# Will this change to a Trainium2 kernel pass its check?

The kernel runs 3 model parts in a row (gemma1b, dsv2, olmo1) on the 8 cores of one Trainium2 chip. It is written with Tile and Bass and kept as a source tree under src/, which a build step joins into one file. The check builds it, runs it in the instruction-level simulator with the race detector on, and compares the outputs with a reference. The source before the change passes.

## The change

~~~diff
--- a/src/common/ffn.py
+++ b/src/common/ffn.py
@@ -33,6 +33,24 @@
         if i + ring >= len(tiles) and (not split or len(tiles) <= ring):
             s.free(dve, counts[-1], bank, *[second] * bool(wide))
     return counts
+def lift_waiting(nc, s, tiles, depth, gate, up, moving, place, columns):
+    for i in tiles:
+        bank, at = place(i)
+        for w, first in ((gate, at), (up, at + columns)):
+            for k in range(depth):
+                last = nc.tensor.matmul(bank[: w(i, k).shape[-1], first : first + columns], w(i, k), moving(k), start=k == 0, stop=k == depth - 1)
+    return s.pe.up(last)
+def leave_waiting(nc, s, groups, columns, act_fn, act, hidden):
+    ring, counts = act.shape[1], []
+    for j, (bank, tiles, rows) in enumerate(groups):
+        n = len(tiles)
+        got = bank[:rows, : 2 * columns * n].rearrange("p (i w c) -> p i w c", i=n, w=2)
+        lit = act[:rows, j % ring, : columns * n].rearrange("p (i c) -> p i c", i=n)
+        if j >= ring:
+            nc.scalar.wait_ge(s.dve.sem, counts[j - ring])
+        nc.vector.wait_ge(s.act.sem, s.act.up(nc.scalar.activation(lit, got[:, :, 0, :], act_fn)))
+        counts.append(s.dve.up(nc.vector.tensor_tensor(hidden(tiles)[:rows], lit, got[:, :, 1, :], ALU.mult)))
+        s.free(s.dve, counts[-1], bank)
 def lower(nc, s, banks, outs, depth, down, hidden, ready, out, columns, view, halves=None, between=None, beside=None, sent=()):
     pe, sc, dve = s.pe, s.act, s.dve
     ring, freed, last_of = len(banks), [], {}
--- a/src/dsv2/keys.py
+++ b/src/dsv2/keys.py
@@ -2,15 +2,15 @@
 from src.dsv2.config import LATENT_TILES as L
 def rotary(env, m):
     nc, c, b = env.nc, env.c, env.banks
-    with env.lanes.section("dsv2.rotary", [m.latall, m.lv, m.kr, m.kt, c.turn32, c.cos2, c.sin2, b[4]]) as s:
+    with env.lanes.section("dsv2.rotary", [m.latall, m.lv, m.kr, m.kt, c.turn32, c.cos2, c.sin2, b[1]]) as s:
         pe, dve, pool = s.pe, s.dve, s.pool
         raw = m.latall[:, :, L, :]
-        swapped = pe.up(nc.tensor.matmul(b[4][:, :256], c.turn32[:, :], raw, start=True, stop=True))
+        swapped = pe.up(nc.tensor.matmul(b[1][:, :256], c.turn32[:, :], raw, start=True, stop=True))
         wide, order = (lambda ap: ap.rearrange("p (c j) -> p c j", c=8)), (lambda ap: ap.rearrange("p (j c) -> p c j", c=8))
         with_cos = pool.up(nc.gpsimd.tensor_tensor(wide(m.kt[:, 0, :]), raw, order(c.cos2[:]), ALU.mult))
         s.free(pool, pool.up(nc.gpsimd.tensor_copy(m.lv[:].rearrange("p k (c j) -> p c k j", c=8), m.latall[:, :, :L, :])), m.lv)
         nc.vector.wait_ge(pe.sem, swapped)
-        t = dve.up(nc.vector.tensor_tensor(wide(m.kt[:, 1, :]), wide(b[4][:, :256]), order(c.sin2[:]), ALU.mult))
+        t = dve.up(nc.vector.tensor_tensor(wide(m.kt[:, 1, :]), wide(b[1][:, :256]), order(c.sin2[:]), ALU.mult))
         nc.vector.wait_ge(dve.sem, t)
         nc.vector.wait_ge(pool.sem, with_cos)
         for h in range(2):
@@ -19,7 +19,7 @@
 def prepare(env, m):
     env.nc.gpsimd.memset(m.kr[:], 0.0)
 def run(env, m):
-    nc, b = env.nc, [env.banks[i] for i in (5, 6, 7, 4)]
+    nc, b = env.nc, [env.banks[i] for i in (2, 4, 5, 6)]
     with env.lanes.section("dsv2.keys", [m.latall, m.lv, m.lift, m.kn, m.v, *b]) as s:
         pe, act = s.pe, s.act
         for h in range(2):
--- a/src/dsv2/queries.py
+++ b/src/dsv2/queries.py
@@ -2,13 +2,14 @@
 from src.common.consts import ACT, ALU
 from src.dsv2.config import GEMMA_TILES as G, SCALE, TILES
 ORDER = (2, 0, 1)
+BANK = {2: 3, 0: 5, 1: 6}
 def products(env, m):
     nc, b = env.nc, env.banks
-    with env.lanes.section("dsv2.queries", [m.yall, m.wq, m.wqr, *b[:3]]) as s:
+    with env.lanes.section("dsv2.queries", [m.yall, m.wq, m.wqr, *(b[i] for i in BANK.values())]) as s:
         for n in ORDER:
             for k in range(G):
                 w = m.wqr[:, k, :] if n == 2 else m.wq[:, k, 192 * n : 192 * n + 128]
-                last = nc.tensor.matmul(b[n][:, :256], w, m.yall[:, :, k, :], start=k == 0, stop=k == G - 1)
+                last = nc.tensor.matmul(b[BANK[n]][:, :256], w, m.yall[:, :, k, :], start=k == 0, stop=k == G - 1)
             s.pe.up(last)
 def squares(env, m):
     with env.lanes.section("dsv2.squares", [m.yall, m.sqall]) as s:
@@ -22,20 +23,20 @@
     return s.pe.up(last)
 def turn(env, m):
     nc, c, b = env.nc, env.c, env.banks
-    uses = [m.q, m.t, m.sqall, m.rsq, c.turn32, c.cos2, c.sin2, c.weights2, c.eps, *b[:4], b[7]]
+    uses = [m.q, m.t, m.sqall, m.rsq, c.turn32, c.cos2, c.sin2, c.weights2, c.eps, b[0], *(b[i] for i in BANK.values()), b[7]]
     with env.lanes.section("dsv2.turn", uses) as s:
         pe, act, dve, pool = s.pe, s.act, s.dve, s.pool
         wide, order = (lambda ap: ap.rearrange("p (c j) -> p c j", c=8)), (lambda ap: ap.rearrange("p (j c) -> p c j", c=8))
-        got = act.up(nc.scalar.activation(m.q[:, 2, :], b[2][:, :256], ACT.Copy, scale=SCALE))
+        got = act.up(nc.scalar.activation(m.q[:, 2, :], b[BANK[2]][:, :256], ACT.Copy, scale=SCALE))
         sums = _roots(env, s, m, b[7])
         nc.tensor.wait_ge(act.sem, got)
-        swapped = pe.up(nc.tensor.matmul(b[3][:, :256], c.turn32[:, :], m.q[:, 2, :], start=True, stop=True))
+        swapped = pe.up(nc.tensor.matmul(b[0][:, :256], c.turn32[:, :], m.q[:, 2, :], start=True, stop=True))
         nc.gpsimd.wait_ge(act.sem, got)
         with_cos = pool.up(nc.gpsimd.tensor_tensor(wide(m.t[:, 0, :]), wide(m.q[:, 2, :]), order(c.cos2[:]), ALU.mult))
         nc.vector.wait_ge(pe.sem, swapped)
-        t = dve.up(nc.vector.tensor_tensor(wide(m.t[:, 1, :]), wide(b[3][:, :256]), order(c.sin2[:]), ALU.mult))
+        t = dve.up(nc.vector.tensor_tensor(wide(m.t[:, 1, :]), wide(b[0][:, :256]), order(c.sin2[:]), ALU.mult))
         for n in (0, 1):
-            act.up(nc.scalar.activation(m.q[:, n, :], b[n][:, :256], ACT.Copy, scale=SCALE))
+            act.up(nc.scalar.activation(m.q[:, n, :], b[BANK[n]][:, :256], ACT.Copy, scale=SCALE))
         root = norms.root(nc, s, m.rsq[:], b[7][:, 0:2], c.eps[:, 4:5], (pe, sums), scale=1.0 / 2048)
         nc.vector.wait_ge(dve.sem, t)
         nc.vector.wait_ge(pool.sem, with_cos)
--- a/src/gemma1b/ffn.py
+++ b/src/gemma1b/ffn.py
@@ -4,12 +4,14 @@
 TILES_ROWS = [(i, rows) for i, (_, rows) in enumerate(HIDDEN_TILES)]
 AT = [at for at, _ in HIDDEN_TILES]
 ROWS = [rows for _, rows in HIDDEN_TILES]
+MORE = 8 * (OWN - FIRST)
+WAIT = {0: (0, 1), 1: (2, 3), 2: (4, 5), 4: (6,)}
+def _weights(m):
+    gate = lambda i, k: m.gate[:, k, AT[i] : AT[i] + ROWS[i]]
+    return gate, lambda i, k: m.up0[:, k, AT[i] : AT[i] + ROWS[i]] if k < LATE else m.up1[:, k - LATE, AT[i] : AT[i] + ROWS[i]]
 def _lift(nc, s, m, banks, tiles, hid, moving, columns, between=None):
     return ffn.lift(
-        nc, s, banks, tiles, TILES,
-        lambda i, k: m.gate[:, k, AT[i] : AT[i] + ROWS[i]],
-        lambda i, k: m.up0[:, k, AT[i] : AT[i] + ROWS[i]] if k < LATE else m.up1[:, k - LATE, AT[i] : AT[i] + ROWS[i]],
-        moving,
+        nc, s, banks, tiles, TILES, *_weights(m), moving,
         ACT.Gelu_apprx_tanh, lambda i: m.act[:, i, :], lambda i: hid[: ROWS[i], i, :], columns, between=between,
     )
 def _lower(nc, s, m, banks, outs, hid, out, ready, columns, halves=None, between=None):
@@ -28,12 +30,17 @@
         ready = _lift(nc, s, m, b[0:3], TILES_ROWS, m.hida, lambda k: m.hall[:, :, k, :], 8 * FIRST, between=lambda i: early(s, i))
         out = ffn.in_halves(SPLIT, m.parta0, m.parta1)
         _lower(nc, s, m, b[3:7], range(TILES), m.hida, out, ready, 8 * FIRST, (SPLIT, m.parta0, m.parta1), lambda i: late(s, i))
-def lift_piece(env, m, first, last, banks=(0, 1, 2)):
-    nc, lanes, b = env.nc, env.lanes, [env.banks[i] for i in banks]
-    with lanes.section("gemma.lift", [m.hallc, m.gate, m.up0, m.up1, m.act, m.hidb, *b[: min(3, last - first)]]) as s:
-        _lift(nc, s, m, b[0:3], TILES_ROWS[first:last], m.hidb, lambda k: m.hallc[:, :, k, :], 8 * (OWN - FIRST))
+def lift_waiting(env, m, *tiles):
+    place = {i: (env.banks[b], 2 * MORE * j) for b, group in WAIT.items() for j, i in enumerate(group)}
+    banks = {id(place[i][0]): place[i][0] for i in tiles}.values()
+    with env.lanes.section("gemma.lift", [m.hallc, m.gate, m.up0, m.up1, *banks]) as s:
+        ffn.lift_waiting(env.nc, s, tiles, TILES, *_weights(m), lambda k: m.hallc[:, :, k, :], place.get, MORE)
+def leave_waiting(env, m):
+    groups = [(env.banks[b], tiles, ROWS[tiles[-1]]) for b, tiles in WAIT.items()]
+    with env.lanes.section("gemma.leave", [m.act, m.hidb, *(bank for bank, _, _ in groups)]) as s:
+        ffn.leave_waiting(env.nc, s, groups, MORE, ACT.Gelu_apprx_tanh, m.act, lambda tiles: m.hidb[:, tiles[0] : tiles[-1] + 1, :])
 def lower_piece(env, m, first, last):
     nc, lanes, b = env.nc, env.lanes, env.banks
     with lanes.section("gemma.lower", [m.hidb, (m.down0, m.down1)[first // SPLIT], (m.down0, m.down1)[(last - 1) // SPLIT], m.partb, *b[3 : 3 + min(3, last - first)]]) as s:
-        _lower(nc, s, m, b[3:6], range(first, last), m.hidb, lambda n: m.partb[:, :, n, :], (), 8 * (OWN - FIRST))
+        _lower(nc, s, m, b[3:6], range(first, last), m.hidb, lambda n: m.partb[:, :, n, :], (), MORE)
 
--- a/src/gemma1b/fold.py
+++ b/src/gemma1b/fold.py
@@ -1,28 +1,25 @@
 from src.common import ffn, norms
 from src.common.consts import ALU, gain
 from src.gemma1b.config import FIRST, OWN, SPLIT, TILES
-def run(env, m, second, out):
-    start(env, m, second)
-    finish(env, m, second, out)
+PARTS = ((0, SPLIT), (SPLIT, TILES))
 def _view(m, second):
     a, z = (FIRST, OWN) if second else (0, FIRST)
     return z - a, m.fsq[:, :, : z - a], m.fold[:, :, : z - a]
-def start(env, m, second):
-    nc, c, bank = env.nc, env.c, env.banks[7]
+def start(env, m, part=None):
+    nc, c, second = env.nc, env.c, part is None
     t, sq, yg = _view(m, second)
-    parts = [(0, TILES, m.sumsb)] if second else [(0, SPLIT, m.sumsa0), (SPLIT, TILES, m.sumsa1)]
-    with env.lanes.section("gemma.fold", [*(sums for _, _, sums in parts), m.fold, m.fsq, c.ident, c.gain, bank]) as s:
+    (a, z), sums, bank = ((0, TILES), m.sumsb, env.banks[7]) if second else (PARTS[part], (m.sumsa0, m.sumsa1)[part], env.banks[7 - part])
+    with env.lanes.section("gemma.fold", [sums, m.fold, m.fsq, c.ident, c.gain, bank]) as s:
         s.warm()
-        for first, last, sums in parts:
-            full = ffn.fold(nc, s.pe, c.ident, bank[:, first * t : last * t], lambda r: sums[:, r, :, :])
-        y = bank[:, : TILES * t].rearrange("p (n t) -> p n t", n=TILES)
+        full = ffn.fold(nc, s.pe, c.ident, bank[:, : (z - a) * t], lambda r: sums[:, r, :, :])
+        y = bank[:, : (z - a) * t].rearrange("p (n t) -> p n t", n=z - a)
         nc.scalar.wait_ge(s.pe.sem, full)
-        got = s.act.up(norms.squares(nc, sq, y))
+        got = s.act.up(norms.squares(nc, sq[:, a:z, :], y))
         s.free(s.act, got, m.fsq)
         nc.vector.wait_ge(s.act.sem, got)
-        s.dve.up(nc.vector.tensor_tensor(yg, y, norms.over_tokens(gain(c, "gemma1b_g_m2"), t), ALU.mult))
+        s.dve.up(nc.vector.tensor_tensor(yg[:, a:z, :], y, norms.over_tokens(gain(c, "gemma1b_g_m2")[:, a:z], t), ALU.mult))
 def finish(env, m, second, out):
-    nc, c, bank = env.nc, env.c, env.banks[6]
+    nc, c, bank = env.nc, env.c, env.banks[6 if second else 5]
     t, sq, yg = _view(m, second)
     x1 = m.x1b if second else m.x1
     with env.lanes.section("gemma.folded", [m.fold, m.fsq, m.rs2, x1, out, c.ones, c.eps, bank]) as s:
--- a/src/schedule.py
+++ b/src/schedule.py
@@ -96,8 +96,14 @@
     d_keys.prepare(env, d)
     tensors, keys = d_layer.fold_kv(env, d)
     more, queries = d_layer.fold_q(env, d)
-    early = lambda s, i: keys(s, range(2 * i - 10, 2 * i - 8)) if i > 4 else None
-    late = lambda s, i: keys(s, [i + 4]) if i < 5 else queries(s, range(FOLDED)) if i == 8 else None
+    early = lambda s, i: keys(s, range(2 * i - 8, 2 * i - 6)) if i > 3 else None
+    def late(s, i):
+        if i < 3:
+            keys(s, [i + 6])
+        elif i == 3:
+            env.nc.scalar.preload_act_table_set(LOG_EXP)
+        else:
+            queries(s, [i - 4])
     g_ffn.first(env, g, (*tensors, *more), early, late)
 def dsv2_attention(env, d, g, o):
     nc, tc, stream = env.nc, env.tc, env.stream
@@ -108,18 +114,22 @@
         stream.sent(env.lanes)
         stream.gate()
         stream.batch(lifts[0])
-        g_ffn.lift_piece(env, g, 0, 4)
-        nc.scalar.preload_act_table_set(LOG_EXP)
-        g_fold.run(env, g, False, d.y0a)
+        g_ffn.lift_waiting(env, g, 0)
+        g_fold.start(env, g, 0)
+        g_ffn.lift_waiting(env, g, 1)
+        g_fold.start(env, g, 1)
+        g_fold.finish(env, g, False, d.y0a)
+        g_ffn.lift_waiting(env, g, 2)
         r.gather(2, d.y0a[:])
         d_latent.run(env, d)
         r.gather(3, d.lat[:])
         stream.sent(env.lanes)
         stream.gate()
         stream.run([load] for load in lifts[1:3])
+        g_ffn.lift_waiting(env, g, 3, 4, 5, 6)
         d_layer.fold_rest(env, d, range(FOLDED, GEMMA_TILES))
         nc.scalar.preload_act_table_set(GELU)
-        g_ffn.lift_piece(env, g, 4, 7, banks=(3, 4, 6))
+        g_ffn.leave_waiting(env, g)
         d_ffn.prepare(env, d.up1)
         d_ffn.prepare_lower(env, d)
         stream.batch(lifts[3])
@@ -157,7 +167,7 @@
     more = o_layer.loads(env, o)
     stream.run((more["k"][:2], more["k"][2:]))
     env.nc.scalar.preload_act_table_set(LOG_EXP)
-    g_fold.start(env, g, True)
+    g_fold.start(env, g)
     d_ffn.pack_more(env, d)
     g_fold.finish(env, g, True, env.c.y0t)
     env.nc.scalar.preload_act_table_set(SILU)
~~~

## Review

Which steps stand in order around the new lift_waiting and leave_waiting calls?

~~~text
$ cat -n src/schedule.py | sed -n '60,139p'
60	    setup.identity(nc, env.lanes, env.c, t)
61	    with Round(tc, [g.kvall[:], g.ysums0[:], g.ysums1[:], g.hall[:], g.hallc[:]]) as r:
62	        g_entry.own(env, g, t)
63	        setup.fill_gains(nc, env.lanes, env.arena, env.c, t)
64	        setup.fill_own(nc, env.lanes, env.arena, env.c, t)
65	        g_keys.run(env, g, t)
66	        r.gather(0, g.kvo[:])
67	        stream.sent(env.lanes)
68	        stream.gate()
69	        lifts = g_layer.lift_loads(env, g)
70	        stream.run(([wo], [lifts[0]], [lifts[1]]))
71	        setup.fill_queries(nc, env.lanes, env.arena, env.c, t)
72	        setup.mask(nc, env.lanes, env.c, t)
73	        g_queries.run(env, g)
74	        g_entry.residual(env, g)
75	        g_scores.run(env, g)
76	        setup.load_rest(nc, env.ins, env.c, t)
77	        g_mix.run(env, g)
78	        r.scatter(1, g.yhead0[:])
79	        r.scatter(2, g.yhead1[:])
80	        stream.sent(env.lanes)
81	        stream.gate()
82	        stream.batch(lifts[2])
83	        g_attn_out.run(env, g)
84	        r.gather(3, g.h2[:])
85	        stream.sent(env.lanes, [g.pause])
86	        r.gather(4, g.h2c[:])
87	        ffn.warm(env, env.banks[7], g.gate, 5)
88	        setup.fill_rest(nc, env.lanes, env.arena, env.c, t)
89	def gemma_ffn(env, g, d):
90	    stream = env.stream
91	    stream.gate()
92	    down0, down1 = g_layer.lower_loads(env, g)
93	    more = d_layer.attention_loads(env, d)
94	    stream.run(([more["w_kv"]], down0, down1, [more["w_q"]], [more["w_lift"]], more["w_o"]))
95	    d_ffn.prepare(env, d.gate0, d.gate1, d.up0)
96	    d_keys.prepare(env, d)
97	    tensors, keys = d_layer.fold_kv(env, d)
98	    more, queries = d_layer.fold_q(env, d)
99	    early = lambda s, i: keys(s, range(2 * i - 10, 2 * i - 8)) if i > 4 else None
100	    late = lambda s, i: keys(s, [i + 4]) if i < 5 else queries(s, range(FOLDED)) if i == 8 else None
101	    g_ffn.first(env, g, (*tensors, *more), early, late)
102	def dsv2_attention(env, d, g, o):
103	    nc, tc, stream = env.nc, env.tc, env.stream
104	    lifts = d_layer.lift_loads(env, d)
105	    with Round(tc, [g.sumsa0[:], g.sumsa1[:], d.yall[:], d.latall[:]]) as r:
106	        r.scatter(0, g.parta0[:])
107	        r.scatter(1, g.parta1[:])
108	        stream.sent(env.lanes)
109	        stream.gate()
110	        stream.batch(lifts[0])
111	        g_ffn.lift_piece(env, g, 0, 4)
112	        nc.scalar.preload_act_table_set(LOG_EXP)
113	        g_fold.run(env, g, False, d.y0a)
114	        r.gather(2, d.y0a[:])
115	        d_latent.run(env, d)
116	        r.gather(3, d.lat[:])
117	        stream.sent(env.lanes)
118	        stream.gate()
119	        stream.run([load] for load in lifts[1:3])
120	        d_layer.fold_rest(env, d, range(FOLDED, GEMMA_TILES))
121	        nc.scalar.preload_act_table_set(GELU)
122	        g_ffn.lift_piece(env, g, 4, 7, banks=(3, 4, 6))
123	        d_ffn.prepare(env, d.up1)
124	        d_ffn.prepare_lower(env, d)
125	        stream.batch(lifts[3])
126	        nc.scalar.preload_act_table_set(LOG_EXP)
127	        d_queries.squares(env, d)
128	        d_queries.products(env, d)
129	        d_queries.turn(env, d)
130	        d_keys.rotary(env, d)
131	        d_keys.run(env, d)
132	    env.nc.gpsimd.tensor_copy(env.c.y0t[:, :, :OWN], d.y0a[:])
133	    d_scores.run(env, d)
134	def dsv2_out(env, d, g, o):
135	    stream = env.stream
136	    with Round(env.tc, [d.sumsx[:], d.sums0[:], d.sums1[:], d.hall2a[:], d.hall2b[:], g.sumsb[:]]) as r:
137	        d_mix.start(env, d)
138	        r.scatter(0, d.partx[:])
139	        d_mix.products(env, d, 0)
~~~

The section order is printed: lift_piece(0, 4), fold run, latent, fold_rest, lift_piece(4, 7), then DSV2 queries and keys. What waits did lift set on banks, act tiles and hidden tiles?

~~~text
$ cat -n src/common/ffn.py | sed -n '1,80p'
1	from src.common.consts import ALU
2	def lift(nc, s, banks, tiles, depth, gate, up, moving, act_fn, act, hidden, columns, split=0, between=None):
3	    pe, sc, dve = s.pe, s.act, s.dve
4	    ring, counts, fulls = 3 if split else len(banks), [], {}
5	    def products(bank, at, w, m, ks):
6	        for k in ks:
7	            last = nc.tensor.matmul(bank[: w(m, k).shape[-1], at : at + columns], w(m, k), moving(k), start=k == 0, stop=k == depth - 1)
8	        return last
9	    if split:
10	        for ks in (range(split), range(split, depth)):
11	            for i, (m, _) in enumerate(tiles[:ring]):
12	                products(banks[2 * i], 0, gate, m, ks)
13	                last = products(banks[2 * i + 1], 0, up, m, ks)
14	                if ks[-1] == depth - 1:
15	                    fulls[i] = pe.up(last)
16	    for i, (m, rows) in enumerate(tiles):
17	        wide = split and i < ring
18	        bank, second = (banks[2 * i], banks[2 * i + 1]) if wide else (banks[i % ring],) * 2
19	        at = 0 if wide else 256
20	        if not wide:
21	            if i >= ring:
22	                nc.tensor.wait_ge(dve.sem, counts[i - ring])
23	            products(bank, 0, gate, m, range(depth))
24	            fulls[i] = pe.up(products(bank, 256, up, m, range(depth)))
25	        if between:
26	            between(i)
27	        nc.scalar.wait_ge(pe.sem, fulls[i])
28	        if i >= ring:
29	            nc.scalar.wait_ge(dve.sem, counts[i - ring])
30	        lit = sc.up(nc.scalar.activation(act(i % ring)[:rows, :columns], bank[:rows, :columns], act_fn))
31	        nc.vector.wait_ge(sc.sem, lit)
32	        counts.append(dve.up(nc.vector.tensor_tensor(hidden(m), act(i % ring)[:rows, :columns], second[:rows, at : at + columns], ALU.mult)))
33	        if i + ring >= len(tiles) and (not split or len(tiles) <= ring):
34	            s.free(dve, counts[-1], bank, *[second] * bool(wide))
35	    return counts
36	def lower(nc, s, banks, outs, depth, down, hidden, ready, out, columns, view, halves=None, between=None, beside=None, sent=()):
37	    pe, sc, dve = s.pe, s.act, s.dve
38	    ring, freed, last_of = len(banks), [], {}
39	    def product(i, n, k):
40	        last = nc.tensor.matmul(banks[i % ring][:, :columns], down(n, k), hidden(k), start=k == 0, stop=k == depth - 1)
41	        full = pe.up(last) if k == depth - 1 else None
42	        if beside:
43	            next(beside, None)
44	        return full
45	    early = outs[: ring - 1] if ready else ()
46	    for i, n in enumerate(early):
47	        for k in range(depth - 1):
48	            if i == 0:
49	                nc.tensor.wait_ge(dve.sem, ready[min(max(k, 2), depth - 2)])
50	            product(i, n, k)
51	    for i, n in enumerate(outs):
52	        if i >= ring:
53	            line, count = freed[i - ring]
54	            nc.tensor.wait_ge(line.sem, count)
55	        if i == 0 and ready:
56	            nc.tensor.wait_ge(dve.sem, ready[depth - 1])
57	        for k in range(depth - 1 if i < len(early) else 0, depth):
58	            full = product(i, n, k)
59	        bank = banks[i % ring]
60	        if i % 2:
61	            nc.vector.wait_ge(pe.sem, full)
62	            freed.append((dve, dve.up(nc.vector.tensor_copy(out(n), view(bank[:, :columns])))))
63	        else:
64	            nc.scalar.wait_ge(pe.sem, full)
65	            freed.append((sc, sc.up(nc.scalar.copy(out(n), view(bank[:, :columns])))))
66	        last_of[freed[-1][0]] = freed[-1][1]
67	        if halves and n in (halves[0] - 1, outs[-1]):
68	            for line, count in last_of.items():
69	                s.free(line, count, halves[1] if n < halves[0] else halves[2])
70	        elif sent and n == outs[-1]:
71	            for line, count in last_of.items():
72	                s.free(line, count, sent)
73	        if between:
74	            between(i)
75	    for _ in beside or ():
76	        pass
77	    if halves or sent:
78	        for line in last_of:
79	            s.tick(line)
80	def warm(env, bank, weights, count):
~~~

The constants of Gemma and DSV2 decide tile counts. Which values do the config modules give?

~~~text
$ grep -rnE '^[A-Z_, ]+ = |banks\b.*=|banks=' src
src/olmo1/config.py:1:WIDTH, TILES, OWN, SEQS = 2048, 16, 6, 48
src/olmo1/config.py:2:HEADS, HEAD, PAST = 2, 128, 128
src/olmo1/config.py:3:PAIRS = HEADS * SEQS
src/olmo1/config.py:4:CHUNK = 24
src/olmo1/config.py:5:HALF = PAST // 2
src/olmo1/config.py:6:SCALE = 0.088388348
src/olmo1/plan.py:2:TABLE = {
src/olmo1/cache.py:3:BANKS = ((0, 1, 2), (3, 4, 0), (1, 2, 3), (4, 0, 1))
src/main.py:3:ALL = ("core_a", "core_b", "hbm")
src/gemma1b/config.py:1:TOKENS, WIDTH, TILES = 384, 1152, 9
src/gemma1b/config.py:2:HEADS, HEAD = 4, 256
src/gemma1b/config.py:3:OWN = 48
src/gemma1b/config.py:4:SPLIT = 5
src/gemma1b/config.py:5:FIRST = 32
src/gemma1b/config.py:6:EARLY = 4
src/gemma1b/config.py:7:LATE = 4
src/gemma1b/config.py:8:HIDDEN = 864
src/gemma1b/config.py:9:HIDDEN_TILES = [(m * 128, min(128, HIDDEN - m * 128)) for m in range(7)]
src/gemma1b/config.py:10:TURN = 24
src/gemma1b/config.py:11:QUERIES = 8 * TURN
src/gemma1b/config.py:12:ROWS = QUERIES // 2
src/gemma1b/plan.py:2:TABLE = {
src/gemma1b/ffn.py:4:TILES_ROWS = [(i, rows) for i, (_, rows) in enumerate(HIDDEN_TILES)]
src/gemma1b/ffn.py:5:AT = [at for at, _ in HIDDEN_TILES]
src/gemma1b/ffn.py:6:ROWS = [rows for _, rows in HIDDEN_TILES]
src/gemma1b/ffn.py:7:def _lift(nc, s, m, banks, tiles, hid, moving, columns, between=None):
src/gemma1b/ffn.py:15:def _lower(nc, s, m, banks, outs, hid, out, ready, columns, halves=None, between=None):
src/gemma1b/ffn.py:31:def lift_piece(env, m, first, last, banks=(0, 1, 2)):
src/gemma1b/heads.py:3:SHARE = 256 * 1e-6 / 1152
src/schedule.py:122:        g_ffn.lift_piece(env, g, 4, 7, banks=(3, 4, 6))
src/common/arena.py:4:CONST, WORK, WEIGHT, END = 0, 7616, 61696, 212800
src/common/arena.py:11:        self.banks = [stack.enter_context(nc.psum_tensor(f"bank{i}", [128, 512], F32)) for i in range(8)]
src/common/stream.py:2:    DEPTH = 8
src/common/order.py:1:ENGINES = {"pe": "tensor", "act": "scalar", "dve": "vector", "pool": "gpsimd"}
src/common/order.py:101:    RING = 4
src/common/setup.py:7:AT = WEIGHT + 138752
src/common/setup.py:8:TEMPS = {
src/common/consts.py:4:ALU, ACT = mybir.AluOpType, mybir.ActivationFunctionType
src/common/consts.py:5:FAR = -1e30
src/common/consts.py:7:GAINS = {
(77 lines in all)
~~~

The lift waits on dve counts inside one section, and MORE is 8 * (48 - 32) = 128, so two tiles of 2 * 128 columns fill the 512 columns of a bank. How do sections order accesses of the tiles that they list?

~~~text
$ cat -n src/common/order.py | sed -n '1,80p'
1	ENGINES = {"pe": "tensor", "act": "scalar", "dve": "vector", "pool": "gpsimd"}
2	class Engine:
3	    def __init__(self, engines, line, engine):
4	        self.engines, self.line, self.engine, self.waits = engines, line, engine, []
5	    def wait_ge(self, sem, count):
6	        if self.engines.section:
7	            self.waits.append((sem, count))
8	            self.engines.section.lines[self.line].learn(sem, count)
9	        else:
10	            self.engine.wait_ge(sem, count)
11	    def flush(self):
12	        for sem, count in self.waits:
13	            self.engine.wait_ge(sem, count)
14	        self.waits = []
15	    def __getattr__(self, name):
16	        op = getattr(self.engine, name)
17	        section = self.engines.section
18	        if not section or not callable(op):
19	            return op
20	        def call(*args, **kwargs):
21	            first, self.waits = self.waits[:1], self.waits[1:]
22	            self.flush()
23	            ins = op(*args, **kwargs)
24	            for sem, count in first:
25	                ins.wait_op(sem, count, "sem-ge")
26	            section.lines[self.line].touch(ins, [*args, *kwargs.values()])
27	            return ins
28	        return call if name not in ("lower_ap", "preload_act_table_set") else op
29	class Engines:
30	    def __init__(self, nc):
31	        self.nc, self.section = nc, None
32	        for line, name in ENGINES.items():
33	            setattr(self, name, Engine(self, line, getattr(nc, name)))
34	    def __getattr__(self, name):
35	        return getattr(self.nc, name)
36	class Line:
37	    def __init__(self, section, sem):
38	        self.section, self.sem, self.n = section, sem, 0
39	        self.order, self.open, self.last = {}, [], {}
40	        self.known, self.marks = {}, [{}]
41	    def learn(self, sem, count):
42	        for line in self.section.lines.values():
43	            if line.sem is sem:
44	                seen = {**(line.marks[count] if count <= line.n else {}), line: count}
45	                self.known |= {other: max(n, self.known.get(other, 0)) for other, n in seen.items()}
46	    def touch(self, ins, operands):
47	        self.order[ins.ins.name] = at = len(self.order)
48	        self.open += [(at, x.tensor.name) for x in operands if hasattr(x, "tensor")]
49	    def up(self, ins):
50	        ins.then_inc(self.sem, 1)
51	        self.n += 1
52	        at = self.order.get(ins.ins.name, -1)
53	        self.last |= {name: self.n for i, name in self.open if i <= at}
54	        self.open = [(i, name) for i, name in self.open if i > at]
55	        self.marks.append({**self.known, self: self.n})
56	        return self.n
57	class Section:
58	    def __init__(self, tc, engines, name, sems, uses):
59	        self.tc, self.engines, self.name, self.uses, self.done = tc, engines, name, list(uses), {}
60	        self.lines = {e: Line(self, sems[e]) for e in ENGINES}
61	        self.early = set()
62	    def __enter__(self):
63	        self.pe, self.act, self.dve, self.pool = self.lines.values()
64	        self.ctx = self.tc.tile_critical(name=self.name, done=self.done)
65	        self.ctx.__enter__()
66	        self.engines.section = self
67	        return self
68	    def free(self, line, count, *tensors):
69	        self.done.setdefault((line.sem, count), []).extend(t[:] for t in tensors)
70	        self.early |= {id(t) for t in tensors}
71	    def warm(self):
72	        self.pool.up(self.tc.nc.gpsimd.nop())
73	    def tick(self, line):
74	        engine = getattr(self.engines, next(ENGINES[e] for e in ENGINES if self.lines[e] is line))
75	        engine.wait_ge(line.sem, line.n)
76	        line.up(engine.nop())
77	    def _users(self, name):
78	        users = [(line, line.last[name]) for line in self.lines.values() if name in line.last]
79	        users = users or [(line, line.n) for line in self.lines.values() if line.n]
80	        for line, n in users:
~~~

The change splits the fold into two parts with separate banks 7 and 6 and finishes in bank 5. What does finish read?

~~~text
$ cat -n src/gemma1b/fold.py | sed -n '1,60p'
1	from src.common import ffn, norms
2	from src.common.consts import ALU, gain
3	from src.gemma1b.config import FIRST, OWN, SPLIT, TILES
4	def run(env, m, second, out):
5	    start(env, m, second)
6	    finish(env, m, second, out)
7	def _view(m, second):
8	    a, z = (FIRST, OWN) if second else (0, FIRST)
9	    return z - a, m.fsq[:, :, : z - a], m.fold[:, :, : z - a]
10	def start(env, m, second):
11	    nc, c, bank = env.nc, env.c, env.banks[7]
12	    t, sq, yg = _view(m, second)
13	    parts = [(0, TILES, m.sumsb)] if second else [(0, SPLIT, m.sumsa0), (SPLIT, TILES, m.sumsa1)]
14	    with env.lanes.section("gemma.fold", [*(sums for _, _, sums in parts), m.fold, m.fsq, c.ident, c.gain, bank]) as s:
15	        s.warm()
16	        for first, last, sums in parts:
17	            full = ffn.fold(nc, s.pe, c.ident, bank[:, first * t : last * t], lambda r: sums[:, r, :, :])
18	        y = bank[:, : TILES * t].rearrange("p (n t) -> p n t", n=TILES)
19	        nc.scalar.wait_ge(s.pe.sem, full)
20	        got = s.act.up(norms.squares(nc, sq, y))
21	        s.free(s.act, got, m.fsq)
22	        nc.vector.wait_ge(s.act.sem, got)
23	        s.dve.up(nc.vector.tensor_tensor(yg, y, norms.over_tokens(gain(c, "gemma1b_g_m2"), t), ALU.mult))
24	def finish(env, m, second, out):
25	    nc, c, bank = env.nc, env.c, env.banks[6]
26	    t, sq, yg = _view(m, second)
27	    x1 = m.x1b if second else m.x1
28	    with env.lanes.section("gemma.folded", [m.fold, m.fsq, m.rs2, x1, out, c.ones, c.eps, bank]) as s:
29	        s.warm()
30	        total = s.pe.up(norms.total(nc, c.ones, bank[:, :t], lambda k: sq[:, k, :], TILES))
31	        root = norms.root(nc, s, m.rs2[:, :t], bank[:, :t], c.eps[:, 0:1], (s.pe, total))
32	        nc.vector.wait_ge(s.act.sem, root)
33	        scaled = s.dve.up(nc.vector.tensor_tensor(yg, yg, norms.over_tiles(m.rs2[:, :t], TILES), ALU.mult))
34	        nc.vector.wait_ge(s.dve.sem, scaled)
35	        dst = out[:, :, FIRST:] if out is c.y0t else out[:]
36	        s.free(s.dve, s.dve.up(nc.vector.tensor_tensor(dst, yg, x1[:], ALU.add)), out)
37	        s.tick(s.dve)
~~~

The changed hooks call keys and queries, the work functions that fold_kv and fold_q of the DSV2 layer return; fold_rest is called in dsv2_attention. Which banks and engines do keys and queries use?

~~~text
$ cat -n src/dsv2/layer.py | sed -n '1,80p'
1	from src.common.consts import ACT, ALU, gain
2	from src.common.stream import pieces
3	from src.dsv2.config import GEMMA_TILES as G, TILES
4	def rows(env, name):
5	    return env.ins["dsv2_" + name].rearrange("(k p) n -> p k n", p=128)
6	def attention_loads(env, m):
7	    loads = {name: (w, rows(env, name)) for w, name in ((m.wkv, "w_kv"), (m.wq, "w_q"), (m.lift, "w_lift"))}
8	    loads["w_o"] = pieces(m.wo, rows(env, "w_o"), (1,))
9	    return loads
10	def _fold(nc, s, m, c, w, k, freed, parts):
11	    g = lambda k: gain(c, "dsv2_g_a")[:, k : k + 1]
12	    if k + G < TILES:
13	        term = m.wtmp[:, k % 2, : w.shape[2]]
14	        if k - 2 in freed:
15	            nc.scalar.wait_ge(s.dve.sem, freed[k - 2])
16	        nc.vector.wait_ge(s.act.sem, s.act.up(nc.scalar.activation(term, w[:, k + G, :], ACT.Copy, scale=g(k + G))))
17	    for to, columns in parts:
18	        if k + G < TILES:
19	            ins = nc.vector.scalar_tensor_tensor(to, columns(w[:, k, :]), g(k), columns(term), ALU.mult, ALU.add)
20	        else:
21	            ins = nc.vector.tensor_scalar(to, columns(w[:, k, :]), g(k), None, ALU.mult)
22	        freed[k] = s.dve.up(ins)
23	def fold_kv(env, m):
24	    freed = {}
25	    def work(s, tiles):
26	        for k in tiles:
27	            rotary = m.wkr[:, k, :].rearrange("p (r e) -> p r e", r=2), lambda ap: ap[:, 512:576].unsqueeze(1).to_broadcast([128, 2, 64])
28	            _fold(env.nc, s, m, env.c, m.wkv, k, freed, [(m.wkv[:, k, :512], lambda ap: ap[:, :512]), rotary])
29	    return (m.wkv, m.wkr, m.wtmp, env.c.gain), work
30	def fold_q(env, m):
31	    freed = {}
32	    heads = lambda ap: ap.rearrange("p (h e) -> p h e", h=2)
33	    def work(s, tiles):
34	        for k in tiles:
35	            rotary = heads(m.wqr[:, k, :]), lambda ap: heads(ap)[:, :, 128:192]
36	            _fold(env.nc, s, m, env.c, m.wq, k, freed, [(heads(m.wq[:, k, :])[:, :, :128], lambda ap: heads(ap)[:, :, :128]), rotary])
37	    return (m.wq, m.wqr, m.wtmp, env.c.gain), work
38	def fold_rest(env, m, tiles):
39	    tensors, work = fold_q(env, m)
40	    with env.lanes.section("dsv2.fold_q", tensors) as s:
41	        work(s, tiles)
42	def lift_loads(env, m):
43	    out = []
44	    for name, tensors in (("w_gate", (m.gate0, m.gate1)), ("w_up", (m.up0, m.up1))):
45	        for i, t in enumerate(tensors):
46	            out.append((t, rows(env, name)[:, 8 * i : 8 * i + 8, :], t[:, : 8 * 684].rearrange("p (k n) -> p k n", k=8)))
47	    return out
48	def lower_loads(env, m):
49	    out = []
50	    for i, t in enumerate((m.down0, m.down1)):
51	        down = env.ins["dsv2_w_down"][:, 1024 * i : 1024 * i + 1024]
52	        out.append([(t, down[:640, :].rearrange("(k p) n -> p k n", p=128), t[:, :5, :]), (t, down[640:, :], t[:44, 5, :])])
53	    return out
~~~

In fold_q the freed map starts empty, so queries(k=0) has no wait of its own before the ACT write of wtmp[:, 0]; keys tile 6 reads that slot. Hazards to close: that slot, waiting banks 0, 1, 2, 4 under other users, m.act ring, and fold parts in banks 7 and 6. What are FOLDED, GEMMA_TILES and TILES, and where is wtmp touched?

~~~text
$ grep -rnE 'FOLDED|GEMMA_TILES|TILES =|TILES, |wtmp' src
src/olmo1/config.py:1:WIDTH, TILES, OWN, SEQS = 2048, 16, 6, 48
src/olmo1/entry.py:3:from src.olmo1.config import OWN, TILES, WIDTH
src/gemma1b/config.py:1:TOKENS, WIDTH, TILES = 384, 1152, 9
src/gemma1b/config.py:9:HIDDEN_TILES = [(m * 128, min(128, HIDDEN - m * 128)) for m in range(7)]
src/gemma1b/output.py:4:from src.gemma1b.config import OWN, TILES, WIDTH
src/gemma1b/output.py:8:        leave.rows(env.nc, s, (b[4], b[7]), c.ident, lambda k: c.y0t[:, k, :], OWN, TILES, m.nat)
src/gemma1b/layer.py:1:from src.gemma1b.config import EARLY, HIDDEN_TILES, LATE, SPLIT, WIDTH
src/gemma1b/fold.py:13:    parts = [(0, TILES, m.sumsb)] if second else [(0, SPLIT, m.sumsa0), (SPLIT, TILES, m.sumsa1)]
src/gemma1b/ffn.py:3:from src.gemma1b.config import FIRST, HIDDEN_TILES, LATE, OWN, SPLIT, TILES
src/gemma1b/attn_out.py:3:from src.gemma1b.config import FIRST, HEADS, OWN, SPLIT, TILES, TURN
src/gemma1b/attn_out.py:11:        for a, z, sums in ((0, SPLIT, m.ysums0), (SPLIT, TILES, m.ysums1)):
src/gemma1b/attn_out.py:23:        gains = gain(c, "gemma1b_g_a2").unsqueeze(2).unsqueeze(3).to_broadcast([128, TILES, 2, TURN])
src/schedule.py:35:from src.dsv2.config import FOLDED, GEMMA_TILES, OWN, SPLIT
src/schedule.py:100:    late = lambda s, i: keys(s, [i + 4]) if i < 5 else queries(s, range(FOLDED)) if i == 8 else None
src/schedule.py:120:        d_layer.fold_rest(env, d, range(FOLDED, GEMMA_TILES))
src/dsv2/latent.py:3:from src.dsv2.config import GEMMA_TILES as G, LATENT_TILES as L, OWN, TILES
src/dsv2/queries.py:3:from src.dsv2.config import GEMMA_TILES as G, SCALE, TILES
src/dsv2/config.py:1:WIDTH, TILES, OWN = 2048, 16, 32
src/dsv2/config.py:3:FOLDED = 5
src/dsv2/config.py:4:GEMMA_TILES = 9
src/dsv2/config.py:6:LATENT_TILES = 4
src/dsv2/layer.py:3:from src.dsv2.config import GEMMA_TILES as G, TILES
src/dsv2/layer.py:13:        term = m.wtmp[:, k % 2, : w.shape[2]]
src/dsv2/layer.py:29:    return (m.wkv, m.wkr, m.wtmp, env.c.gain), work
src/dsv2/layer.py:37:    return (m.wq, m.wqr, m.wtmp, env.c.gain), work
src/dsv2/plan.py:15:    "wtmp": (A + 39712, [128, 2, 576], F32),
src/dsv2/attn_out.py:3:from src.dsv2.config import FIRST, GEMMA_TILES as G, OWN, SPLIT, TILES
src/dsv2/attn_out.py:21:            for first, last, res in ((0, G, 0), (G, TILES, G)):
~~~

What do docs say of how races between engines are found and ordered?

~~~text
$ grep -rnE '[Rr]ace' docs
(library or docs, not printed)
~~~

The waiting tiles of bank 0 are issued before the latent section. Which banks does it use?

~~~text
$ cat -n src/dsv2/latent.py | sed -n '1,50p'
1	from src.common import norms
2	from src.common.consts import ACT, ALU, gain
3	from src.dsv2.config import GEMMA_TILES as G, LATENT_TILES as L, OWN, TILES
4	SHARE = 512 * 1e-6 / 2048
5	def run(env, m):
6	    nc, lanes, c, b = env.nc, env.lanes, env.c, env.banks
7	    uses = [m.y0a, m.sq, m.rs, m.wkv, m.wkr, m.lat, m.latg, m.lsq, m.lrs, c.ones, c.gain, c.eps, b[5], b[6], b[7]]
8	    with lanes.section("dsv2.latent", uses) as s:
9	        s.warm()
10	        pe, act, dve = s.pe, s.act, s.dve
11	        squared = act.up(norms.squares(nc, m.sq[:], m.y0a[:]))
12	        for n in range(L + 1):
13	            for k in range(G):
14	                w = m.wkv[:, k, 128 * n : 128 * n + 128] if n < L else m.wkr[:, k, :]
15	                last = nc.tensor.matmul(b[5][:, OWN * n : OWN * n + OWN], w, m.y0a[:, k, :], start=k == 0, stop=k == G - 1)
16	        down = pe.up(last)
17	        nc.tensor.wait_ge(act.sem, squared)
18	        of_x = pe.up(norms.total(nc, c.ones, b[7][:, :OWN], lambda k: m.sq[:, k % G, :], TILES))
19	        y = b[5][:, : L * OWN].rearrange("p (n t) -> p n t", n=L)
20	        nc.scalar.wait_ge(pe.sem, down)
21	        sq = act.up(norms.squares(nc, m.lsq[:], y))
22	        nc.tensor.wait_ge(act.sem, sq)
23	        total = pe.up(norms.total(nc, c.ones, b[6][:, :OWN], lambda k: m.lsq[:, k, :], L))
24	        nc.vector.wait_ge(pe.sem, of_x)
25	        share = dve.up(nc.vector.tensor_scalar(m.lrs[:], b[7][:, :OWN], SHARE, None, ALU.mult))
26	        nc.vector.wait_ge(pe.sem, total)
27	        nc.vector.wait_ge(dve.sem, share)
28	        both = dve.up(nc.vector.tensor_tensor(m.lrs[:], m.lrs[:], b[6][:, :OWN], ALU.add))
29	        nc.vector.wait_ge(act.sem, sq)
30	        lg = dve.up(nc.vector.tensor_tensor(m.latg[:], y, norms.over_tokens(gain(c, "dsv2_g_c"), OWN), ALU.mult))
31	        root = norms.root(nc, s, m.lrs[:], m.lrs[:], c.eps[:, 3:4], (dve, both))
32	        first = norms.root(nc, s, m.rs[:], b[7][:, :OWN], c.eps[:, 4:5], (dve, share), scale=1.0 / 2048)
33	        nc.vector.wait_ge(act.sem, root)
34	        nc.vector.wait_ge(dve.sem, lg)
35	        dve.up(nc.vector.tensor_tensor(m.lat[:, :L, :], m.latg[:], norms.over_tiles(m.lrs[:], L), ALU.mult))
36	        nc.vector.wait_ge(act.sem, first)
37	        s.free(dve, dve.up(nc.vector.tensor_tensor(m.lat[:, L, :], b[5][:, L * OWN : L * OWN + OWN], m.rs[:], ALU.mult)), m.lat)
38	        s.tick(dve)
~~~

A section that leaves a written bank open until a later section depends on Tile's ordering of critical sections. How does the Tile page describe critical sections and their order?

~~~text
$ grep -rnE 'tile_critical|critical section|Critical section' docs/trainium-docs/programming-models/02-tile.md
(library or docs, not printed)
~~~

Does the Tile page, lines 116 to 175, say that nothing orders raw accesses inside a section body?

~~~text
$ cat -n docs/trainium-docs/programming-models/02-tile.md | sed -n '116,175p'
(library or docs, not printed)
~~~

The Tile page says that Tile adds no waits between the instructions of a section body. The SBUF rule of the detector for reads stays open and likely includes a write after an unordered read. Does the check report wtmp slot 0 of gemma.ffn?

## Verdict

1. The change moves the folds inside gemma.ffn: keys tile 6 from late(2) to late(0), queries tile 0 from late(8) to late(4).
2. src/dsv2/layer.py lines 12 to 22: for k = 6, 6 + 9 < 16, so ACT writes wtmp[:, 0] and DVE reads it. Queries tile 0 writes the same slot on ACT; its own freed map (line 31) is empty, so line 15 gives no wait. Tile adds none between the instructions of a body.
3. Before: the DVE read in late(2) preceded the DVE copy freed[3]. PE waited for it before output 7 (ffn.py lines 52 to 54), and ACT waited for PE at output 8.
4. Now: the read follows ready[6]. The first DVE count covering it that PE waits for in lower is freed[1], at output 5. Output 4 needs freed[0], an ACT count. ACT in late(4) is therefore not ordered after the read.
5. Slot 1 is covered: keys tile 5 is read at lift tile 6, before ready[6], which PE awaits.
6. Banks: waiting tiles use 0, 1, 2, 4, with 2 * 128 columns a tile, so 512 in banks 0, 1 and 2 and 256 in bank 4; the fold uses 7, 6, 5 and latent 5, 6, 7. fold_rest takes no bank. The leave ring waits on ACT for counts[0].
7. Open: tile placement by Tile's scheduler around waiting sections; these list their tensors. The wtmp race weighs most.

Forecast: data race.

## The check

~~~text
tile_stack_gemma1b_dsv2_olmo1.py: 48 modules, 2023 lines
E   concourse.bass_interp.WorkerRaceCondition: Worker process crashed during simulation: 1 (exit code 1), 2 (exit code 1), 3 (exit code 1), 4 (exit code 1), 5 (exit code 1), 6 (exit code 1), 7 (exit code 1), 8 (exit code 1)
E   Worker 1 raised bass_rust.RaceCondition: Single-core race (core 0)
E   WRITE(timed_kernel/dsv2_wtmp_185) without proper synchronization with prior op READ(timed_kernel/dsv2_wtmp_185) which is DVE instruction #104, but this WRITE is only synchronized with DVE instructions through #103.
E   Prior Instruction I-1108 : DVE TensorScalarPtr wait:S[lane_act1]>=25 out=[dt.bfloat16@timed_kernel/dsv2_wkv_173_set+3456:[[9216, 128], [1, 512]]] in=[dt.bfloat16@timed_kernel/dsv2_wkv_173_set+3456:[[9216, 128], [1, 512]], dt.float32@timed_kernel/const_gain_99_set+46:[[94, 128], [1, 1]], dt.float32@timed_kernel/dsv2_wtmp_185_set:[[1152, 128], [1, 512]]] op0=AluOpType.mult reverse0=False op1=AluOpType.add reverse1=False apply_transpose=False is_tensor_scalar_addr=False is_scalar_tensor_tensor=True is_tensor_tensor_scan=False negate_second_output=False  update:S[lane_dve1]++1 layer=timed_kernel
E   Current Instruction I-1135 : ACT Activation wait:S[stream1]>=80 out=[dt.float32@timed_kernel/dsv2_wtmp_185_set:[[1152, 128], [1, 384]]] in=[dt.bfloat16@timed_kernel/dsv2_wq_174_set+3456:[[6144, 128], [1, 384]], 0, dt.float32@timed_kernel/const_gain_99_set+49:[[94, 128], [1, 1]], 0] func=ActivationFunctionType.Copy  update:S[lane_act1]++1 layer=timed_kernel
E   Prior READ AP: PhysicalAccessPattern(ap=[[1152, 128], [1, 512]], offset=0, dtype=dt.float32, dynamic_ap_info=None, memref='timed_kernel/dsv2_wtmp_185', memsetref='timed_kernel/dsv2_wtmp_185_set', shape_register=None, bass_ap=None)
E   Current WRITE AP: PhysicalAccessPattern(ap=[[1152, 128], [1, 384]], offset=0, dtype=dt.float32, dynamic_ap_info=None, memref='timed_kernel/dsv2_wtmp_185', memsetref='timed_kernel/dsv2_wtmp_185_set', shape_register=None, bass_ap=None)
E   Shadow view of prior READ:700
E   Shadow view of current WRITE:845
E   Prior Instruction Traceback:
E     File "test_sim_stack_gemma1b_dsv2_olmo1.py", line 1161, in test_tile_stack_gemma1b_dsv2_olmo1
E       _rtest()
E     File "test_sim_stack_gemma1b_dsv2_olmo1.py", line 867, in test_tile_stack_gemma1b_dsv2_olmo1
E       _ret = tile_stack_gemma1b_dsv2_olmo1_kernel(tc, ins, outs)
E     File "src/main.py:17, in tile_stack_gemma1b_dsv2_olmo1_kernel
E       schedule__run(tc, {name: ap for name, ap in ins.items()}, outs, stack)
E     File "src/schedule.py:45, in schedule__run
E       schedule__gemma_ffn(env, g, d)
E     File "src/schedule.py:107, in schedule__gemma_ffn
E       gemma1b_ffn__first(env, g, (*tensors, *more), early, late)
E     File "src/gemma1b/ffn.py:32, in gemma1b_ffn__first
E       gemma1b_ffn___lower(nc, s, m, b[3:7], range(gemma1b_config__TILES), m.hida, out, ready, 8 * gemma1b_config__FIRST, (gemma1b_config__SPLIT, m.parta0, m.parta1), lambda i: late(s, i))
E     File "src/gemma1b/ffn.py:19, in gemma1b_ffn___lower
E       common_ffn__lower(
E     File "src/common/ffn.py:92, in common_ffn__lower
E       between(i)
E     File "src/gemma1b/ffn.py:32, in <lambda>
E       gemma1b_ffn___lower(nc, s, m, b[3:7], range(gemma1b_config__TILES), m.hida, out, ready, 8 * gemma1b_config__FIRST, (gemma1b_config__SPLIT, m.parta0, m.parta1), lambda i: late(s, i))
E     File "src/schedule.py:102, in late
E       keys(s, [i + 6])
E     File "src/dsv2/layer.py:28, in work
E       dsv2_layer___fold(env.nc, s, m, env.c, m.wkv, k, freed, [(m.wkv[:, k, :512], lambda ap: ap[:, :512]), rotary])
E     File "src/dsv2/layer.py:19, in dsv2_layer___fold
E       ins = nc.vector.scalar_tensor_tensor(to, columns(w[:, k, :]), g(k), columns(term), common_consts__ALU.mult, common_consts__ALU.add)
E     File "src/common/order.py:23, in call
E       ins = op(*args, **kwargs)
E   Current Instruction Traceback:
E     File "test_sim_stack_gemma1b_dsv2_olmo1.py", line 1161, in test_tile_stack_gemma1b_dsv2_olmo1
E       _rtest()
E     File "test_sim_stack_gemma1b_dsv2_olmo1.py", line 867, in test_tile_stack_gemma1b_dsv2_olmo1
...
E     File "src/common/order.py:23, in call
E       ins = op(*args, **kwargs)
E   caused by RuntimeError: in instruction I-1135: OpDebugInfo(OpDebugInfoData { op_name: None, tensorizer_id: None, filename: Some("tile_stack_gemma1b_dsv2_olmo1.py"), lineno: Some(87), bass_funcname: Some("common_order__Engine.__getattr__.<locals>.call"), kernel_name: Some("test_tile_stack_gemma1b_dsv2_olmo1:timed_kernel"), 
E   (The other workers' errors are in this exception's `raised`, and on stderr.)
1 failed
~~~

## Finding the cause

The race is confirmed: ACT instruction I-1135 writes wtmp columns 0 to 383 of slot 0 while DVE instruction #104, the keys read of 512 columns from late(0), is covered only through #103. Which lines of src call fold_kv, fold_q, fold_rest or _fold, so that one map can be shared between keys and queries?

~~~text
$ grep -rnE 'fold_kv|fold_q|fold_rest|_fold\(|freed' src
src/olmo1/cache.py:9:        freed = []
src/olmo1/cache.py:13:                line, count = freed[g - len(b)]
src/olmo1/cache.py:22:                freed.append((dve, dve.up(nc.vector.tensor_copy(dst, got))))
src/olmo1/cache.py:25:                freed.append((act, act.up(nc.scalar.copy(dst, got))))
src/schedule.py:97:    tensors, keys = d_layer.fold_kv(env, d)
src/schedule.py:98:    more, queries = d_layer.fold_q(env, d)
src/schedule.py:130:        d_layer.fold_rest(env, d, range(FOLDED, GEMMA_TILES))
src/common/ffn.py:56:    ring, freed, last_of = len(banks), [], {}
src/common/ffn.py:71:            line, count = freed[i - ring]
src/common/ffn.py:80:            freed.append((dve, dve.up(nc.vector.tensor_copy(out(n), view(bank[:, :columns])))))
src/common/ffn.py:83:            freed.append((sc, sc.up(nc.scalar.copy(out(n), view(bank[:, :columns])))))
src/common/ffn.py:84:        last_of[freed[-1][0]] = freed[-1][1]
src/dsv2/layer.py:10:def _fold(nc, s, m, c, w, k, freed, parts):
src/dsv2/layer.py:14:        if k - 2 in freed:
src/dsv2/layer.py:15:            nc.scalar.wait_ge(s.dve.sem, freed[k - 2])
src/dsv2/layer.py:22:        freed[k] = s.dve.up(ins)
src/dsv2/layer.py:23:def fold_kv(env, m):
src/dsv2/layer.py:24:    freed = {}
src/dsv2/layer.py:28:            _fold(env.nc, s, m, env.c, m.wkv, k, freed, [(m.wkv[:, k, :512], lambda ap: ap[:, :512]), rotary])
src/dsv2/layer.py:30:def fold_q(env, m):
src/dsv2/layer.py:31:    freed = {}
src/dsv2/layer.py:36:            _fold(env.nc, s, m, env.c, m.wq, k, freed, [(heads(m.wq[:, k, :])[:, :, :128], lambda ap: heads(ap)[:, :, :128]), rotary])
src/dsv2/layer.py:38:def fold_rest(env, m, tiles):
src/dsv2/layer.py:39:    tensors, work = fold_q(env, m)
src/dsv2/layer.py:40:    with env.lanes.section("dsv2.fold_q", tensors) as s:
~~~

Each caller is printed: schedule.py lines 97 and 98 build the two folds of one section with separate freed maps, and line 39 of layer.py builds one for a section of its own. Does the check pass when the maps are shared by slot of wtmp?

The message names dsv2_wtmp: ACT I-1135 writes columns 0 to 383 of slot 0 and knows DVE through #103, while DVE #104 (I-1108, traced from keys(s, [i + 6])) reads that slot. Lines 14 and 15 of src/dsv2/layer.py wait for freed[k - 2], but fold_q starts with an empty map of its own (line 31), so queries tile 0 has no wait for keys tile 6. The old hook put five lower outputs (4 to 8) and their bank waits between the DVE copy after that read and the write. The new late hook reads in late(0) and writes in late(4); PE awaits freed[1] of DVE only before output 5. One map keyed by the slot of wtmp, shared by both folds in the section, gives the write a wait of its own.

~~~diff
--- a/src/dsv2/layer.py
+++ b/src/dsv2/layer.py
@@ -11,24 +11,24 @@
     g = lambda k: gain(c, "dsv2_g_a")[:, k : k + 1]
     if k + G < TILES:
         term = m.wtmp[:, k % 2, : w.shape[2]]
-        if k - 2 in freed:
-            nc.scalar.wait_ge(s.dve.sem, freed[k - 2])
+        if k % 2 in freed:
+            nc.scalar.wait_ge(s.dve.sem, freed[k % 2])
         nc.vector.wait_ge(s.act.sem, s.act.up(nc.scalar.activation(term, w[:, k + G, :], ACT.Copy, scale=g(k + G))))
     for to, columns in parts:
         if k + G < TILES:
             ins = nc.vector.scalar_tensor_tensor(to, columns(w[:, k, :]), g(k), columns(term), ALU.mult, ALU.add)
         else:
             ins = nc.vector.tensor_scalar(to, columns(w[:, k, :]), g(k), None, ALU.mult)
-        freed[k] = s.dve.up(ins)
-def fold_kv(env, m):
-    freed = {}
+        count = s.dve.up(ins)
+        if k + G < TILES:
+            freed[k % 2] = count
+def fold_kv(env, m, freed):
     def work(s, tiles):
         for k in tiles:
             rotary = m.wkr[:, k, :].rearrange("p (r e) -> p r e", r=2), lambda ap: ap[:, 512:576].unsqueeze(1).to_broadcast([128, 2, 64])
             _fold(env.nc, s, m, env.c, m.wkv, k, freed, [(m.wkv[:, k, :512], lambda ap: ap[:, :512]), rotary])
     return (m.wkv, m.wkr, m.wtmp, env.c.gain), work
-def fold_q(env, m):
-    freed = {}
+def fold_q(env, m, freed):
     heads = lambda ap: ap.rearrange("p (h e) -> p h e", h=2)
     def work(s, tiles):
         for k in tiles:
@@ -36,7 +36,7 @@
             _fold(env.nc, s, m, env.c, m.wq, k, freed, [(heads(m.wq[:, k, :])[:, :, :128], lambda ap: heads(ap)[:, :, :128]), rotary])
     return (m.wq, m.wqr, m.wtmp, env.c.gain), work
 def fold_rest(env, m, tiles):
-    tensors, work = fold_q(env, m)
+    tensors, work = fold_q(env, m, {})
     with env.lanes.section("dsv2.fold_q", tensors) as s:
         work(s, tiles)
 def lift_loads(env, m):
--- a/src/schedule.py
+++ b/src/schedule.py
@@ -94,8 +94,9 @@
     stream.run(([more["w_kv"]], down0, down1, [more["w_q"]], [more["w_lift"]], more["w_o"]))
     d_ffn.prepare(env, d.gate0, d.gate1, d.up0)
     d_keys.prepare(env, d)
-    tensors, keys = d_layer.fold_kv(env, d)
-    more, queries = d_layer.fold_q(env, d)
+    freed = {}
+    tensors, keys = d_layer.fold_kv(env, d, freed)
+    more, queries = d_layer.fold_q(env, d, freed)
     early = lambda s, i: keys(s, range(2 * i - 8, 2 * i - 6)) if i > 3 else None
     def late(s, i):
         if i < 3:
~~~

The check likely passes. Queries tile 0 waits on ACT for the last DVE count of keys tile 6 and tile 1 for that of keys tile 5, both issued earlier on DVE, so no cycle arises. The moved folds and the waiting tiles stay as the change placed them.

~~~text
tile_stack_gemma1b_dsv2_olmo1.py: 48 modules, 2024 lines
Relative error of output 0 in the simulator: 5.159e-03
Relative error of output 1 in the simulator: 6.776e-03
Relative error of output 2 in the simulator: 7.658e-03
1 passed
~~~

The fix was run again with one part left out at a time (lines of the changed kernel):
- src/dsv2/layer.py:14: needed; without it: E   concourse.bass_interp.WorkerRaceCondition: Worker process crashed during simulation: 1 (exit code 1), 2 (exit code 1), 3 (exit code 1), 4 (exit code 1), 5 (exit code 1), 6 (exit code 1), 7 (exit c
- src/dsv2/layer.py:22: needed; without it: E   TypeError: dsv2_layer__fold_kv() takes 2 positional arguments but 3 were given
- src/dsv2/layer.py:30: needed; without it: E   TypeError: dsv2_layer__fold_q() takes 2 positional arguments but 3 were given
- src/dsv2/layer.py:39: needed; without it: E   TypeError: dsv2_layer__fold_q() missing 1 required positional argument: 'freed'
- src/schedule.py:97: needed; without it: E   TypeError: dsv2_layer__fold_kv() missing 1 required positional argument: 'freed'

## Why

In gemma.ffn, the changed late hook in src/schedule.py folds keys tile 6 in late(0) and queries tile 0 in late(4). Both use slot 0 of wtmp: DVE reads it for the keys, ACT writes it for the queries. In src/dsv2/layer.py fold_q began with an empty freed map, so that write had no wait of its own. PE waits for freed[1], a DVE count that covers the read, only before lower output 5, after late(4). The RaceCondition shows the write synchronized with DVE through #103; the read was #104. With one shared map keyed by slot, the check passed. Without layer.py line 14 a WorkerRaceCondition returned, its text cut before any tensor.

Queries tile 0 reused slot 0 safely where lower's bank waits or a shared freed map ordered its write after the keys' read, and raced where neither did.

Read before the verdict: src/schedule.py:60-139, src/common/ffn.py:1-80, src/common/order.py:1-80, src/gemma1b/fold.py:1-60, src/dsv2/layer.py:1-80, src/dsv2/latent.py:1-50, docs/trainium-docs/programming-models/02-tile.md:116-175.
